# Will this change to a Trainium2 kernel pass its check?

The kernel runs 3 model parts in a row (lintf, moonenc, read2) on the 8 cores of one Trainium2 chip. It is written with Tile and Bass and kept as a source tree under src/, which a build step joins into one file. The check builds it, runs it in the instruction-level simulator with the race detector on, and compares the outputs with a reference. The source before the change passes.

## The change

~~~diff
--- a/src/lintf/norm1.py
+++ b/src/lintf/norm1.py
@@ -7,7 +7,7 @@
     pe, act, c = K.pe, K.act, K.c
     for n in ("g_a", "b_a", "g_m", "b_m"):
         pe.wait_ge(K.ring[N["l." + n] % RING], 16 * (N["l." + n] // RING + 1))
-    psum = banks.half(K.pairs, 3)
+    psum = banks.half(K.pairs, 5)
     vectors.turn(pe, c, psum, C.VEC, 4, C.D, 8).then_inc(K.vec, 1)
     act.wait_ge(K.vec, 1)
     vectors.out(act, c.cols[:, :32], psum, 4, 8).then_inc(K.vec, 1)
--- a/src/lintf/program.py
+++ b/src/lintf/program.py
@@ -16,13 +16,14 @@
     def spin(bank, count):
         warm.spin(K.pe, K.c.ident, banks.bank(K.pairs, bank), count)
     start(K)
-    spin(4, 9)
+    spin(4, 15)
+    norm1.rows(K)
+    norm1.turns(K, [0])
     norm1.columns(K)
-    spin(4, 4)
-    norm1.rows(K)
-    for i in range(3):
+    for i in (1, 2):
+        spin(7, 3)
         norm1.turns(K, [i])
-        spin(7, 3)
+    spin(7, 3)
     norm1.out_act(K, 0, range(8))
     project.sums(K, 0)
     project.elu_act(K, 0)
--- a/src/lintf/project.py
+++ b/src/lintf/project.py
@@ -18,6 +18,7 @@
     row = slice(C.ROW_QK, C.ROW_QK + 1)
     ones = K.c.ones[row, :].unsqueeze(1).to_broadcast([1, 3, P])
     if g == 0:
+        pe.wait_ge(K.vec, 2)
         for n in ("b_q", "b_k", "wq", "wk", "wv"):
             pe.wait_ge(K.ring[N["l." + n] % RING], 16 * (N["l." + n] // RING + 1))
     order = range(C.KB) if g == 0 else (4, 0, 5, 1, 6, 2, 7, 3)
~~~

## Review

The change moves the columns step after rows and the turns of tile 0 and moves its PSUM half from 3 to 5; it edits norm1.py, program.py and project.py in src/lintf. What do the rows, turns, columns and out_act functions in norm1.py wait on and increment?

~~~text
$ cat -n src/lintf/norm1.py | sed -n '1,70p'
1	from src.common import banks, mm, norm, vectors
2	from src.common.names import AF, OP
3	from src.common.stream import RING
4	from src.lintf import config as C
5	from src.order import N
6	def columns(K):
7	    pe, act, c = K.pe, K.act, K.c
8	    for n in ("g_a", "b_a", "g_m", "b_m"):
9	        pe.wait_ge(K.ring[N["l." + n] % RING], 16 * (N["l." + n] // RING + 1))
10	    psum = banks.half(K.pairs, 3)
11	    vectors.turn(pe, c, psum, C.VEC, 4, C.D, 8).then_inc(K.vec, 1)
12	    act.wait_ge(K.vec, 1)
13	    vectors.out(act, c.cols[:, :32], psum, 4, 8).then_inc(K.vec, 1)
14	def stats(K, i):
15	    dve, L, M, n = K.dve, K.l, K.lm, N[f"l.x{i}"]
16	    dve.wait_ge(K.ring[n % RING], 16 * (n // RING + 1))
17	    norm.moments(dve, L.st[:, i % 2], L.x[:, i, :], C.D).then_inc(M.dv1, 1)
18	def rows(K):
19	    dve, pool, act, L, M = K.dve, K.pool, K.act, K.l, K.lm
20	    stats(K, 0)
21	    for i in range(C.TILES):
22	        mv, mean, var, rstd = L.mv[:, i], L.mv[:, i, 0:1], L.mv[:, i, 1:2], L.rstd[:, i : i + 1]
23	        dve.wait_ge(M.dv1, max(4 * i, 1))
24	        dve.bn_aggr(mv, L.st[:, i % 2]).then_inc(M.dv1, 1)
25	        dve.wait_ge(M.dv1, 4 * i + 2)
26	        dve.tensor_scalar(var, var, C.EPS, None, OP.add).then_inc(M.dv1, 1)
27	        pool.wait_ge(M.dv1, 4 * i + 3)
28	        norm.inverse(pool, rstd, var, K.c.half[:]).then_inc(M.po1, 1)
29	        if i < 5:
30	            stats(K, i + 1)
31	        dve.wait_ge(M.po1, i + 1)
32	        if i < 3:
33	            norm.minus(dve, L.nmr[:, i : i + 1], mean, rstd).then_inc(M.dv1, 1)
34	            act.wait_ge(M.dv1, 4 * i + 5)
35	            norm.center_act(act, L.xh[:, i, :], L.x[:, i, :], L.nmr[:, i : i + 1], rstd).then_inc(M.ac1, 1)
36	        else:
37	            dve.wait_ge(M.pe1, i - 2)
38	            norm.center(dve, L.xh[:, i % 3, :], L.x[:, i, :], mean, rstd).then_inc(M.dv1, 1)
39	def turns(K, tiles):
40	    pe, L, M = K.pe, K.l, K.lm
41	    for i in tiles:
42	        if i < 3:
43	            pe.wait_ge(M.ac1, i + 1)
44	        else:
45	            pe.wait_ge(M.dv1, min(4 * i + 5, 24))
46	        x = L.xh[:, i % 3, :].rearrange("p (c j) -> p j c", j=8)
47	        for b in range(4):
48	            if i == 3:
49	                pe.wait_ge(M.ac1, 2 * b + 5)
50	            out = banks.half(K.pairs, b)[:, :768].rearrange("p (j i c) -> p j i c", j=2, i=3)
51	            last = mm.turn(pe, K.c.ident, [(out[:, j, i % 3, :], x[:, 2 * b + j, :]) for j in range(2)])
52	        last.then_inc(M.pe1, 1)
53	def block(K, g, j):
54	    c = K.c.cols
55	    src = banks.half(K.pairs, j // 2)[:, (j % 2) * C.HALF : (j % 2 + 1) * C.HALF]
56	    return K.l.hT[:, j, g * C.HALF : (g + 1) * C.HALF], src, c[:, C.G_A[j] : C.G_A[j] + 1], c[:, C.B_A[j] : C.B_A[j] + 1]
57	def out_act(K, g, blocks):
58	    act, M = K.act, K.lm
59	    act.wait_ge(K.vec, 2)
60	    act.wait_ge(M.pe1, 3 if g == 0 else 9)
61	    for j in blocks:
62	        dst, src, gain, bias = block(K, g, j)
63	        act.activation(dst, src, AF.Identity, scale=gain, bias=bias).then_inc(M.ac1, 1)
64	def out_dve(K, g, blocks):
65	    dve, M = K.dve, K.lm
66	    dve.wait_ge(K.vec, 2)
67	    dve.wait_ge(M.pe1, 9)
68	    for j in blocks:
69	        dst, src, gain, bias = block(K, g, j)
70	        dve.tensor_scalar(dst, src, gain, bias, OP.mult, OP.add).then_inc(M.dv1, 1)
~~~

norm1.py shows columns (lines 6-13) waiting on four rings and K.vec, rows (18-38) using dv1, po1, ac1, and turns writing halves 0 to 3 (line 50). In what order does program.py call these, and what surrounds them?

~~~text
$ cat -n src/lintf/program.py | sed -n '1,75p'
1	from src.common import banks, exchange, warm
2	from src.common.names import AF
3	from src.lintf import merge, mix, mlp, norm1, project
4	from src.moonenc import program as moonenc
5	from src.moonenc.project import tables
6	from src.read2 import fill
7	from src.read2.config import WINDOWS
8	def start(K):
9	    K.c.make(K.pool, K.made)
10	    K.pool.memset(K.l.va[:], 1.0).then_inc(K.made, 1)
11	    K.pool.memset(K.l.state[:], 0.0).then_inc(K.made, 1)
12	    exchange.credit(K.pool, K.lm.ready, K.lm.out_ready)
13	    K.c.picker(K.nc, K.made)
14	    K.pe.wait_ge(K.made, 3)
15	def run(K):
16	    def spin(bank, count):
17	        warm.spin(K.pe, K.c.ident, banks.bank(K.pairs, bank), count)
18	    start(K)
19	    spin(4, 9)
20	    norm1.columns(K)
21	    spin(4, 4)
22	    norm1.rows(K)
23	    for i in range(3):
24	        norm1.turns(K, [i])
25	        spin(7, 3)
26	    norm1.out_act(K, 0, range(8))
27	    project.sums(K, 0)
28	    project.elu_act(K, 0)
29	    norm1.turns(K, range(3, 6))
30	    spin(7, 3)
31	    norm1.out_act(K, 1, range(4))
32	    norm1.out_dve(K, 1, range(4, 8))
33	    project.elu_dve(K, 0)
34	    project.sums(K, 1)
35	    project.elu_act(K, 1)
36	    project.elu_dve(K, 1)
37	    tables(K)
38	    mix.scores(K, lambda count: spin(6, count))
39	    mix.masked(K)
40	    mix.states(K)
41	    mix.outputs(K, lambda count: spin(5, count))
42	    mix.divided(K)
43	    mix.turned(K, lambda count: spin(5, count))
44	    merge.columns(K)
45	    merge.residual(K)
46	    spin(5, 7)
47	    merge.sums(K)
48	    spin(5, 10)
49	    merge.normed(K)
50	    merge.turned(K)
51	    merge.spread(K)
52	    moonenc.prepare(K)
53	    K.act.preload_act_table(AF.Gelu_apprx_tanh)
54	    spin(4, 19)
55	    mlp.up(K, 0)
56	    mlp.up(K, 1)
57	    for i in (0, 1):
58	        mlp.down(K, i)
59	    mlp.send(K, 0)
60	    mlp.up(K, 2)
61	    mlp.up(K, 3)
62	    for i in (2, 3):
63	        mlp.down(K, i)
64	    mlp.send(K, 1)
65	    for i in (4, 5):
66	        mlp.down(K, i)
67	        mlp.send(K, i - 2)
68	    K.act.preload_act_table(AF.Exp)
69	    mlp.bias(K)
70	    mlp.total(K, 0)
71	    fill.window(K, WINDOWS[0])
72	    spin(4, 3)
73	    for p in (1, 2, 3):
74	        mlp.total(K, p)
75	    mlp.result(K)
~~~

program.py lines 19-26 show columns ahead of rows, with the spins on banks 4 and 7; after the change columns follows turns of tile 0. How do half and bank in src/common/banks.py map an index to PSUM?

~~~text
$ cat -n src/common/banks.py | sed -n '1,7p'
1	from src.common.names import BF, F32, P
2	def place(nc):
3	    return [nc.alloc_psum_tensor(f"pair{k}", [P, 2, 512], F32) for k in range(4)]
4	def bank(pairs, k):
5	    return pairs[k // 2][:, k % 2, :]
6	def half(pairs, k):
7	    return pairs[k // 2][:, k % 2, :].bitcast(BF)
~~~

The change also adds a wait on K.vec to project.sums for group 0. Which halves does src/lintf/project.py write, who reads them, and which counters does it wait for?

~~~text
$ cat -n src/lintf/project.py | sed -n '1,69p'
1	from src.common import banks
2	from src.common.names import AF, OP, P
3	from src.common.stream import RING
4	from src.lintf import config as C
5	from src.order import N
6	BANKS = ((4, 5, 6), (7, 4, 5))
7	def wait_block(K, g, j):
8	    if g == 0:
9	        K.pe.wait_ge(K.lm.ac1, 4 + j)
10	    elif j < 4:
11	        K.pe.wait_ge(K.lm.ac1, 16 + j)
12	    else:
13	        K.pe.wait_ge(K.lm.dv1, 21 + j)
14	def sums(K, g):
15	    pe, L, M = K.pe, K.l, K.lm
16	    q, k, v = (banks.bank(K.pairs, b)[:, : C.HALF] for b in BANKS[g])
17	    at = slice(g * C.HALF, (g + 1) * C.HALF)
18	    row = slice(C.ROW_QK, C.ROW_QK + 1)
19	    ones = K.c.ones[row, :].unsqueeze(1).to_broadcast([1, 3, P])
20	    if g == 0:
21	        for n in ("b_q", "b_k", "wq", "wk", "wv"):
22	            pe.wait_ge(K.ring[N["l." + n] % RING], 16 * (N["l." + n] // RING + 1))
23	    order = range(C.KB) if g == 0 else (4, 0, 5, 1, 6, 2, 7, 3)
24	    steps = [(j, s) for j in order for s in "qkv"] if g == 0 else [(j, s) for w in ("qk", "v") for j in order for s in w]
25	    for j, s in steps:
26	        start, stop = j == order[0], j == order[-1]
27	        if g == 1 and start and s != "q":
28	            pe.wait_ge(M.dv1, 29 if s == "k" else 30)
29	        if start and s != "v":
30	            out, at_row = (q, 0) if s == "q" else (k, P)
31	            pe.matmul(out.rearrange("p (i t) -> p i t", i=3), K.c.rows[row, at_row : at_row + P], ones, start=True, stop=False)
32	        if s == "q":
33	            wait_block(K, g, j)
34	            last = pe.matmul(q, L.wq[:, j, :], L.hT[:, j, at], start=False, stop=stop)
35	        elif s == "k":
36	            last = pe.matmul(k, L.wk[:, j, :], L.hT[:, j, at], start=False, stop=stop)
37	        else:
38	            for i in range(3):
39	                tok = slice(g * C.HALF + i * P, g * C.HALF + (i + 1) * P)
40	                last = pe.matmul(v[:, i * P : (i + 1) * P], L.hT[:, j, tok], L.wv[:, j, :], start=start and i == 0, stop=stop, skip_group_check=True)
41	        if stop:
42	            last.then_inc(M.pe1, 1)
43	def elu_act(K, g):
44	    act, L, M = K.act, K.l, K.lm
45	    for n in range(2):
46	        act.wait_ge(M.pe1, 4 + n if g == 0 else 10 + n)
47	        if g == 1:
48	            act.wait_ge(M.dv1, 29 + n)
49	        src = banks.bank(K.pairs, BANKS[g][n])[:, : C.HALF]
50	        act.activation(L.e[:, n, :], src, AF.Relu, scale=-1.0).then_inc(M.ac1, 1)
51	    for n in range(2):
52	        act.wait_ge(M.ac1, 12 + 8 * g + n)
53	        act.activation(L.e[:, n, :], L.e[:, n, :], AF.Exp, scale=-1.0).then_inc(M.ac1, 1)
54	def elu_dve(K, g):
55	    dve, L, M, c = K.dve, K.l, K.lm, K.c
56	    at = slice(g * C.HALF, (g + 1) * C.HALF)
57	    for n, out in enumerate((L.qT, L.kT)):
58	        dve.wait_ge(M.ac1, 14 + 8 * g + n)
59	        src = banks.bank(K.pairs, BANKS[g][n])[:, : C.HALF]
60	        dve.scalar_tensor_tensor(out[:, at], src, 1.0, L.e[:, n, :], OP.add, OP.max).then_inc(M.dv1, 1)
61	    dve.wait_ge(M.pe1, 6 if g == 0 else 12)
62	    dve.wait_ge(K.made, 9)
63	    if g == 0:
64	        dve.wait_ge(K.ring[N["l.b_v"] % RING], 16 * (N["l.b_v"] // RING + 1))
65	    src = banks.bank(K.pairs, BANKS[g][2])[:, : C.HALF].rearrange("p (i h e) -> p i h e", i=3, h=2)
66	    for h in range(2):
67	        bias = c.bv[:, 64 * h : 64 * h + 64].unsqueeze(1).to_broadcast([P, 3, 64])
68	        last = dve.tensor_tensor(L.va[:, 3 * g : 3 * g + 3, h, 0:64], src[:, :, h, :], bias, OP.add)
69	    last.then_inc(M.dv1, 1)
~~~

In norm1.py, K.vec is incremented at lines 11 and 13 and waited at lines 12, 59 and 66. Which other lines of src name the vec semaphore, and do they clear or increment it?

~~~text
$ grep -rnE '\bvec\b' src
src/schedule.py:24:    K.made, K.vec, K.end, K.end2, K.gone, K.gone2 = (tc.alloc_semaphore(n) for n in ("made", "vec", "end", "end2", "gone", "gone2"))
src/common/consts.py:12:        self.vec = z.put("vec", [P, 1024], BF)
src/common/vectors.py:3:    src = c.vec[at : at + n, :width].rearrange("v (p j) -> v j p", j=blocks)
src/moonenc/project.py:11:    pool.tensor_scalar(c.turn[:, 0], c.turn_raw[:], C.SCALE, None, OP.mult).then_inc(M.vec, 1)
src/moonenc/project.py:12:    pool.tensor_copy(c.turn[:, 1], c.turn_raw[:]).then_inc(M.vec, 1)
src/moonenc/project.py:40:    dve.wait_ge(T.vec, 2)
src/moonenc/plan.py:35:NAMES = ("peA", "acA", "dvA", "poA", "peB", "acB", "dvB", "sc", "mx", "ex", "tn", "evd", "eva", "va", "peC", "acC", "dvC", "poC", "vec")
src/moonenc/loads.py:15:            out[f"m.{n}{l}"] = c.vec[row : row + 1, : C.D], ins[n][l : l + 1, :]
src/moonenc/program.py:9:    K.pool.memset(K.m.hM[96:, 3, :], 1.0).then_inc(K.mm.vec, 1)
src/moonenc/program.py:11:        K.pool.wait_ge(K.mm.vec, 3 + n)
src/moonenc/program.py:12:        K.pool.memset(t[:], 0.0).then_inc(K.mm.vec, 1)
src/moonenc/program.py:19:    K.pool.sem_inc(T.vec, 1)
src/moonenc/program.py:21:        e.wait_ge(T.vec, 6)
src/read2/program.py:8:    K.pool.sem_inc(K.mm.vec, 1)
src/read2/program.py:10:        e.wait_ge(K.mm.vec, 7)
src/lintf/norm1.py:11:    vectors.turn(pe, c, psum, C.VEC, 4, C.D, 8).then_inc(K.vec, 1)
src/lintf/norm1.py:12:    act.wait_ge(K.vec, 1)
src/lintf/norm1.py:13:    vectors.out(act, c.cols[:, :32], psum, 4, 8).then_inc(K.vec, 1)
src/lintf/norm1.py:59:    act.wait_ge(K.vec, 2)
src/lintf/norm1.py:66:    dve.wait_ge(K.vec, 2)
src/lintf/mlp.py:23:        act.wait_ge(K.vec, 5)
src/lintf/merge.py:22:    vectors.turn(pe, c, gains, MC.VEC, 4, MC.D, MC.KB).then_inc(K.vec, 1)
src/lintf/merge.py:23:    act.wait_ge(K.vec, 3)
src/lintf/merge.py:24:    vectors.out(act, c.cols[:, C.B_UP : C.B_UP + 4], up, 1, 4).then_inc(K.vec, 1)
src/lintf/merge.py:25:    vectors.out(act, c.cols[: MC.KP, MC.GAIN : MC.GAIN + 16], gains, 4, MC.KB).then_inc(K.vec, 1)
src/lintf/loads.py:18:        out["l." + name] = _row(c.vec, C.VEC + n, ins[name])
src/lintf/loads.py:26:        "l.b_mup": _row(c.vec, C.VEC_UP, ins["b_mup"]),
~~~

half and bank share an index in banks.py, so half 5 is bank 5, the k bank of project.sums group 0, guarded by the added vec wait of 2. How does src/common/stream.py issue the ring loads and what do they wait for?

~~~text
$ cat -n src/common/stream.py | sed -n '1,13p'
1	RING = 16
2	def ring(tc):
3	    return [tc.alloc_semaphore(f"load{k}") for k in range(RING)]
4	def run(queue, K, names, numbers, loads):
5	    for name in names:
6	        if not isinstance(name, str):
7	            marks, semaphore, count = name
8	            queue.wait_ge(getattr(getattr(K, marks), semaphore), count)
9	            continue
10	        n = numbers[name]
11	        if n >= RING:
12	            queue.wait_ge(K.ring[n % RING], 16 * (n // RING))
13	        queue.dma_start(*loads[name]).then_inc(K.ring[n % RING], 16)
~~~

project.py line 6 gives banks 4, 5, 6 to group 0, and bank 4 is spun at program.py line 19 before. What order do src/schedule.py lines build, and which waits and semaphores gate the loads?

~~~text
$ cat -n src/schedule.py | sed -n '1,80p'
1	from types import SimpleNamespace
2	from src import order
3	from src.common import banks, exchange, stream
4	from src.common.consts import Consts
5	from src.common.names import AF, BF
6	from src.lintf import loads as lintf_loads
7	from src.lintf import program as lintf
8	from src.lintf.plan import Marks as LintfMarks
9	from src.lintf.plan import Plan as LintfPlan
10	from src.moonenc import loads as moonenc_loads
11	from src.moonenc import program as moonenc
12	from src.moonenc.plan import Marks as MoonencMarks
13	from src.moonenc.plan import Plan as MoonencPlan
14	from src.read2 import fill
15	from src.read2 import loads as read2_loads
16	from src.read2 import program as read2
17	from src.read2.config import FILL
18	from src.read2.plan import Marks as Read2Marks
19	from src.read2.plan import Plan as Read2Plan
20	def setup(tc, ins):
21	    nc = tc.nc
22	    K = SimpleNamespace(tc=tc, nc=nc, pe=nc.tensor, act=nc.scalar, dve=nc.vector, pool=nc.gpsimd, sp=nc.sync)
23	    K.pairs, K.ring, K.c = banks.place(nc), stream.ring(tc), Consts(nc)
24	    K.made, K.vec, K.end, K.end2, K.gone, K.gone2 = (tc.alloc_semaphore(n) for n in ("made", "vec", "end", "end2", "gone", "gone2"))
25	    K.l, K.lm = LintfPlan(nc), LintfMarks(tc)
26	    K.m, K.mm = MoonencPlan(nc, K.l.y), MoonencMarks(tc)
27	    K.r, K.rm = Read2Plan(nc, K.m.y), Read2Marks(tc)
28	    K.ins = {n: {k[len(n) + 1 :]: v for k, v in ins.items() if k.startswith(n + "_")} for n in ("lintf", "moonenc", "read2")}
29	    return K
30	def weights(K):
31	    loads = lintf_loads.loads(K.l, K.c, K.ins["lintf"]) | moonenc_loads.loads(K.m, K.c, K.ins["moonenc"]) | read2_loads.loads(K.r, K.ins["read2"])
32	    stream.run(K.act, K, order.EARLY, order.N, loads)
33	    stream.run(K.sp, K, order.FIRST, order.N, loads)
34	    pid = K.sp.partition_id()
35	    loads |= lintf_loads.own(K.l, K.ins["lintf"], pid) | moonenc_loads.own(K.c, K.ins["moonenc"], pid)
36	    stream.run(K.sp, K, order.OWN + order.REST, order.N, loads)
37	def spread_results(K, y0, y1):
38	    K.pool.wait_ge(K.rm.land_h2, 16)
39	    exchange.gather(K.pool, y0[:, :, :], K.l.y[:], K.rm.land_y0, K.rm.sent, "R p f -> S R p f")
40	    exchange.gather(K.pool, y1[:, :, :], K.m.y[:], K.rm.land_y1, K.rm.sent, "R p f -> S R p f")
41	    K.sp.wait_ge(K.rm.land_y0, 16)
42	    K.sp.wait_ge(K.rm.land_y1, 16)
43	    K.sp.sem_inc(K.gone, 1)
44	def placed(K):
45	    own = [getattr(K.r, n) for n in K.r.READOUT]
46	    found = []
47	    for plan in (K.c, K.l, K.m, K.r):
48	        for v in vars(plan).values():
49	            found += v if isinstance(v, list) else list(v.values()) if isinstance(v, dict) else [v]
50	    found = [t for t in found if hasattr(t, "alloc_name") and all(t is not o for o in own)]
51	    both = [K.c.ident, K.r.h2A, K.r.tab, K.r.tabT, K.r.tab4, *K.pairs]
52	    results = [K.l.y, K.m.y]
53	    layers = [t[:] for t in found + K.pairs if all(t is not y for y in results)]
54	    return layers, [t[:] for t in results], [t[:] for t in own + both if t is not K.r.finA]
55	def run(tc, ins, outs):
56	    K = setup(tc, ins)
57	    nc = tc.nc
58	    y = [nc.dram_tensor(f"y{n}_all", [8, 96, width], BF) for n, width in ((0, 1024), (1, 416))]
59	    layers, results, readout_only = placed(K)
60	    with tc.tile_critical(name="layers", done={(K.end, 1): layers, (K.gone, 1): [t[:, :, :] for t in y] + results}):
61	        K.act.preload_act_table(AF.Exp)
62	        weights(K)
63	        lintf.run(K)
64	        moonenc.run(K)
65	        read2.enter(K)
66	        fill.wait_all(K, K.pool, len(FILL))
67	        K.pool.sem_inc(K.end, 1)
68	        spread_results(K, *y)
69	    for n in range(2):
70	        nc.sync.dma_start(outs[n].rearrange("(i s r) c -> s i r c", s=8, r=16), y[n][:, :, :].rearrange("s (i r) c -> s i r c", r=16))
71	    tc.no_sync_barrier()
72	    with tc.tile_critical(name="readout", done={(K.end2, 1): readout_only, (K.gone2, 1): [K.r.finA[:]]}):
73	        read2.leave(K)
74	        K.sp.wait_ge(K.rm.land_fin, 16)
75	        K.sp.sem_inc(K.gone2, 1)
76	        for n, sends in (("qkv0", 2), ("qkv1", 2), ("mix0", 1), ("mix1", 1)):
77	            K.pool.wait_ge(getattr(K.mm, "out_" + n), 16 * sends)
78	        K.pool.wait_ge(K.rm.sent, 16 * 10)
79	        K.pool.sem_inc(K.end2, 1)
80	    nc.sync.dma_start(outs[2][:, :], K.r.finA[:])
~~~

stream.py lines 11-13 gate load n on the ring's earlier load. What is the load order number of each name in src/order.py, and where do g_a, the x tiles and the weights stand?

~~~text
$ cat -n src/order.py | sed -n '1,17p'
1	EARLY = ("l.g_a", "l.b_a", "l.g_m", "l.b_m")
2	FIRST = (
3	    "l.x0", "l.x1", "l.x2", "l.x3", "l.x4", "l.x5", "l.b_q", "l.b_k", "l.wq", "l.wk", "l.wv", "l.b_v",
4	    "l.b_o", "l.wo0", "l.wo1", "l.b_mup", "l.wu", "l.wd", "l.b_mdown",
5	    "m.g_a0", "m.g_m0", "m.g_a1", "m.g_m1", "m.b_dn",
6	)
7	OWN = ("l.xo", "m.cos", "m.sin")
8	REST = (
9	    ("lm", "land_mix", 16), ("lm", "out_mix", 16), "m.up0", "m.b_up0",
10	    ("lm", "land_h3", 16), ("lm", "out_h", 64), "r.tab0", "m.wq0", "m.wk0", "m.wv0",
11	    ("lm", "land_p3", 16), ("lm", "out_p", 64), "m.wo0", "r.tab1",
12	    ("mm", "land_qkv0", 16), ("mm", "out_qkv0", 32), "m.dn0", "m.wq1", "m.wk1", "m.wv1",
13	    ("mm", "land_mix0", 16), ("mm", "out_mix0", 16), "r.tab2", ("mm", "peC", 3), "m.wo1", ("mm", "peC", 8), "m.up1", "m.b_up1",
14	    ("mm", "land_qkv1", 16), ("mm", "out_qkv1", 32), "m.dn1", "r.tab3",
15	    ("mm", "land_mix1", 16), ("mm", "out_mix1", 16), "r.tab4", "r.tab5", "r.gate", "r.up", "r.wd", "r.g_m", "r.g_out",
16	)
17	N = {name: n for n, name in enumerate(EARLY + FIRST + OWN + tuple(x for x in REST if isinstance(x, str)))}
~~~

b_o (number 16) may raise ring 0 before the later columns wait. merge.py lines 22-25 increment K.vec and write other columns of c.cols. What orders merge.columns after the waits for 2, and which banks do its transposes use?

~~~text
$ cat -n src/lintf/merge.py | sed -n '1,80p'
1	from src.common import banks, exchange, mm, norm, vectors
2	from src.common.names import AF, OP
3	from src.common.stream import RING
4	from src.lintf import config as C
5	from src.moonenc import config as MC
6	from src.order import N
7	def residual(K):
8	    pe, L, c = K.pe, K.l, K.c
9	    pe.wait_ge(K.lm.ac2, 7)
10	    for n in ("xo", "b_o"):
11	        pe.wait_ge(K.ring[N["l." + n] % RING], 16 * (N["l." + n] // RING + 1))
12	    for n in range(2):
13	        at = slice(512 * n, 512 * n + 512)
14	        pairs = [(c.ones[0:1, :96], c.rows[C.ROW_O : C.ROW_O + 1, at]), (c.ident[:96, :96], L.xo[:, at])]
15	        mm.chain(pe, banks.bank(K.pairs, n)[:96, :], pairs, stop=False)
16	def columns(K):
17	    pe, act, c = K.pe, K.act, K.c
18	    for n in ("l.b_mup", "m.g_a0", "m.g_m0", "m.g_a1", "m.g_m1"):
19	        pe.wait_ge(K.ring[N[n] % RING], 16 * (N[n] // RING + 1))
20	    up, gains = banks.half(K.pairs, 6)[:, :8], banks.half(K.pairs, 7)[: MC.KP, :16]
21	    vectors.turn(pe, c, up, C.VEC_UP, 1, 512, 4)
22	    vectors.turn(pe, c, gains, MC.VEC, 4, MC.D, MC.KB).then_inc(K.vec, 1)
23	    act.wait_ge(K.vec, 3)
24	    vectors.out(act, c.cols[:, C.B_UP : C.B_UP + 4], up, 1, 4).then_inc(K.vec, 1)
25	    vectors.out(act, c.cols[: MC.KP, MC.GAIN : MC.GAIN + 16], gains, 4, MC.KB).then_inc(K.vec, 1)
26	def sums(K):
27	    pe, L, M = K.pe, K.l, K.lm
28	    pe.wait_ge(M.land_mix, 16)
29	    for n in ("wo0", "wo1"):
30	        pe.wait_ge(K.ring[N["l." + n] % RING], 16 * (N["l." + n] // RING + 1))
31	    for n in range(2):
32	        at = slice(512 * n, 512 * n + 512)
33	        mm.chain(pe, banks.bank(K.pairs, n)[:96, :], [(L.mixA[:, r, :], L.wo[:, r, at]) for r in range(8)], start=False).then_inc(M.pe3, 1)
34	def normed(K):
35	    dve, act, pool, L, M = K.dve, K.act, K.pool, K.l, K.lm
36	    half = [banks.bank(K.pairs, n)[:96, :] for n in range(2)]
37	    st, mv, rstd, nmr = L.st[:96, 0], L.mv[:96, 0], L.rstd[:96, 0:1], L.nmr[:96, 0:1]
38	    for n in range(2):
39	        dve.wait_ge(M.pe3, 1 + n)
40	        last = norm.moments(dve, st[:, n : n + 1], half[n], 512)
41	    last.then_inc(M.dv3, 1)
42	    dve.wait_ge(M.dv3, 1)
43	    dve.bn_aggr(mv, st).then_inc(M.dv3, 1)
44	    dve.wait_ge(M.dv3, 2)
45	    dve.tensor_scalar(mv[:, 1:2], mv[:, 1:2], C.EPS, None, OP.add).then_inc(M.dv3, 1)
46	    pool.wait_ge(M.dv3, 3)
47	    norm.inverse(pool, rstd, mv[:, 1:2], K.c.half[:96]).then_inc(M.po3, 1)
48	    dve.wait_ge(M.po3, 1)
49	    norm.minus(dve, nmr, mv[:, 0:1], rstd).then_inc(M.dv3, 1)
50	    norm.center(dve, L.xh2[:, :512], half[0], mv[:, 0:1], rstd).then_inc(M.dv3, 1)
51	    act.wait_ge(M.dv3, 4)
52	    norm.center_act(act, L.xh2[:, 512:], half[1], nmr, rstd).then_inc(M.ac3, 1)
53	def turned(K):
54	    pe, act, dve, L, M, c = K.pe, K.act, K.dve, K.l, K.lm, K.c.cols
55	    pe.wait_ge(M.dv3, 5)
56	    pe.wait_ge(M.ac3, 1)
57	    x = L.xh2[:].rearrange("p (c j) -> p j c", j=8)
58	    for n, blocks in enumerate((range(5), range(5, 8))):
59	        out = banks.half(K.pairs, 2 + n)
60	        mm.turn(pe, K.c.ident, [(out[:, (j % 5) * 96 : (j % 5 + 1) * 96], x[:, j, :]) for j in blocks]).then_inc(M.pe3, 1)
61	    dve.wait_ge(M.pe3, 3)
62	    act.wait_ge(M.pe3, 4)
63	    for j in range(8):
64	        src = banks.half(K.pairs, 2 + j // 5)[:, (j % 5) * 96 : (j % 5 + 1) * 96].rearrange("p (i r) -> p i r", r=16)
65	        gain, bias = c[:, C.G_M[j] : C.G_M[j] + 1], c[:, C.B_M[j] : C.B_M[j] + 1]
66	        if j < 5:
67	            dve.tensor_scalar(L.h2[:, :, j, :], src, gain, bias, OP.mult, OP.add).then_inc(M.dv3, 1)
68	        else:
69	            act.activation(L.h2[:, :, j, :], src, AF.Identity, scale=gain, bias=bias).then_inc(M.ac3, 1)
70	    act.wait_ge(M.dv3, 5)
71	    for n in range(2):
72	        act.activation(L.x2[:, 512 * n : 512 * n + 512], banks.bank(K.pairs, n)[:96, :], AF.Copy).then_inc(M.ac3, 1)
73	def spread(K):
74	    pool, L, M = K.pool, K.l, K.lm
75	    pool.wait_ge(M.dv3, 10)
76	    pool.wait_ge(M.ac3, 4)
77	    for p, (i, n) in enumerate(C.PIECES):
78	        dst = L.h2A[:, 1024 * i : 1024 * (i + n)].rearrange("p (s f) -> p s f", s=8)
79	        src = L.h2[:, i : i + n].rearrange("p i j r -> p (i j r)")
80	        exchange.gather(pool, dst, src, getattr(M, f"land_h{p}"), M.out_h, "R p f -> S p R f")
~~~

Hazards: bank 5 shared with project.sums, c.cols read before norm1.py line 13, waits cycling between PE, DVE and ACT, and vec or ring counts overtaken. Which src/lintf lines address banks, and does another use bank 5 before sums?

~~~text
$ grep -rnE 'banks\.(bank|half)|pairs\[|BANKS|spin' src/lintf
src/lintf/norm1.py:10:    psum = banks.half(K.pairs, 3)
src/lintf/norm1.py:50:            out = banks.half(K.pairs, b)[:, :768].rearrange("p (j i c) -> p j i c", j=2, i=3)
src/lintf/norm1.py:55:    src = banks.half(K.pairs, j // 2)[:, (j % 2) * C.HALF : (j % 2 + 1) * C.HALF]
src/lintf/mix.py:4:def scores(K, spin):
src/lintf/mix.py:7:    out = banks.half(K.pairs, 4)
src/lintf/mix.py:15:                out = banks.bank(K.pairs, b + h)[:, at : at + P]
src/lintf/mix.py:19:    spin(1)
src/lintf/mix.py:24:        src = banks.bank(K.pairs, n)[:, : tiles * P].rearrange("p (i t) -> p i t", t=P)
src/lintf/mix.py:31:    act.activation(L.ktok[:].rearrange("p c e -> p (c e)"), banks.half(K.pairs, 4)[:, : 5 * P], AF.Copy).then_inc(M.ac2, 1)
src/lintf/mix.py:36:            out = banks.bank(K.pairs, bank)[:, (s - slots[0]) * 130 : (s - slots[0] + 1) * 130]
src/lintf/mix.py:40:        src = banks.bank(K.pairs, bank)[:, : len(slots) * 130].rearrange("p (s e) -> p s e", e=130)
src/lintf/mix.py:44:def outputs(K, spin):
src/lintf/mix.py:50:            out = banks.bank(K.pairs, 7 if g == 0 else 4)[:, (i % 3) * 130 : (i % 3 + 1) * 130]
src/lintf/mix.py:58:    spin(1)
src/lintf/mix.py:64:        out = banks.bank(K.pairs, 7 if g == 0 else 4)[:, :390].rearrange("p (i h e) -> p i h e", i=3, h=2)
src/lintf/mix.py:72:def turned(K, spin):
src/lintf/mix.py:76:        out = banks.half(K.pairs, g)
src/lintf/mix.py:78:        spin(2)
src/lintf/mlp.py:17:        acc = banks.bank(K.pairs, 4 + g % 3)
src/lintf/mlp.py:38:    acc = banks.bank(K.pairs, DOWN[i % 3])[:, : C.NEXT]
src/lintf/mlp.py:59:    mm.chain(pe, banks.bank(K.pairs, 2)[:96, : C.NEXT], [(c.ones[row, :96], c.rows[row, : C.NEXT])], stop=False)
src/lintf/mlp.py:66:    m = mm.chain(pe, banks.bank(K.pairs, 2)[:96, : C.NEXT], pairs, start=False, stop=last)
src/lintf/mlp.py:73:    dve.tensor_tensor(L.y[:, : C.NEXT], banks.bank(K.pairs, 2)[:96, : C.NEXT], L.x2[:, : C.NEXT], OP.add).then_inc(M.y, 1)
src/lintf/project.py:6:BANKS = ((4, 5, 6), (7, 4, 5))
src/lintf/project.py:16:    q, k, v = (banks.bank(K.pairs, b)[:, : C.HALF] for b in BANKS[g])
src/lintf/project.py:49:        src = banks.bank(K.pairs, BANKS[g][n])[:, : C.HALF]
src/lintf/project.py:59:        src = banks.bank(K.pairs, BANKS[g][n])[:, : C.HALF]
src/lintf/project.py:65:    src = banks.bank(K.pairs, BANKS[g][2])[:, : C.HALF].rearrange("p (i h e) -> p i h e", i=3, h=2)
src/lintf/merge.py:15:        mm.chain(pe, banks.bank(K.pairs, n)[:96, :], pairs, stop=False)
src/lintf/merge.py:20:    up, gains = banks.half(K.pairs, 6)[:, :8], banks.half(K.pairs, 7)[: MC.KP, :16]
src/lintf/merge.py:33:        mm.chain(pe, banks.bank(K.pairs, n)[:96, :], [(L.mixA[:, r, :], L.wo[:, r, at]) for r in range(8)], start=False).then_inc(M.pe3, 1)
src/lintf/merge.py:36:    half = [banks.bank(K.pairs, n)[:96, :] for n in range(2)]
src/lintf/merge.py:59:        out = banks.half(K.pairs, 2 + n)
src/lintf/merge.py:64:        src = banks.half(K.pairs, 2 + j // 5)[:, (j % 5) * 96 : (j % 5 + 1) * 96].rearrange("p (i r) -> p i r", r=16)
src/lintf/merge.py:72:        act.activation(L.x2[:, 512 * n : 512 * n + 512], banks.bank(K.pairs, n)[:96, :], AF.Copy).then_inc(M.ac3, 1)
src/lintf/late.py:13:        acc = banks.bank(K.pairs, C.LATE[u][0])[:, : C.LATE_N]
src/lintf/late.py:37:        acc = banks.bank(K.pairs, 2 * pair + n)[:96, : C.LATE_N]
src/lintf/program.py:16:    def spin(bank, count):
src/lintf/program.py:17:        warm.spin(K.pe, K.c.ident, banks.bank(K.pairs, bank), count)
src/lintf/program.py:19:    spin(4, 9)
(50 lines in all)
~~~

norm1.py uses ac1, pe1, dv1 and po1 to order tiles, and the wait on pe1 at line 37 could block DVE. Which lines of src name these four counters, so that other increments can be ruled out?

~~~text
$ grep -rnE '\b(pe1|ac1|dv1|po1)\b' src
src/lintf/norm1.py:17:    norm.moments(dve, L.st[:, i % 2], L.x[:, i, :], C.D).then_inc(M.dv1, 1)
src/lintf/norm1.py:23:        dve.wait_ge(M.dv1, max(4 * i, 1))
src/lintf/norm1.py:24:        dve.bn_aggr(mv, L.st[:, i % 2]).then_inc(M.dv1, 1)
src/lintf/norm1.py:25:        dve.wait_ge(M.dv1, 4 * i + 2)
src/lintf/norm1.py:26:        dve.tensor_scalar(var, var, C.EPS, None, OP.add).then_inc(M.dv1, 1)
src/lintf/norm1.py:27:        pool.wait_ge(M.dv1, 4 * i + 3)
src/lintf/norm1.py:28:        norm.inverse(pool, rstd, var, K.c.half[:]).then_inc(M.po1, 1)
src/lintf/norm1.py:31:        dve.wait_ge(M.po1, i + 1)
src/lintf/norm1.py:33:            norm.minus(dve, L.nmr[:, i : i + 1], mean, rstd).then_inc(M.dv1, 1)
src/lintf/norm1.py:34:            act.wait_ge(M.dv1, 4 * i + 5)
src/lintf/norm1.py:35:            norm.center_act(act, L.xh[:, i, :], L.x[:, i, :], L.nmr[:, i : i + 1], rstd).then_inc(M.ac1, 1)
src/lintf/norm1.py:37:            dve.wait_ge(M.pe1, i - 2)
src/lintf/norm1.py:38:            norm.center(dve, L.xh[:, i % 3, :], L.x[:, i, :], mean, rstd).then_inc(M.dv1, 1)
src/lintf/norm1.py:43:            pe.wait_ge(M.ac1, i + 1)
src/lintf/norm1.py:45:            pe.wait_ge(M.dv1, min(4 * i + 5, 24))
src/lintf/norm1.py:49:                pe.wait_ge(M.ac1, 2 * b + 5)
src/lintf/norm1.py:52:        last.then_inc(M.pe1, 1)
src/lintf/norm1.py:60:    act.wait_ge(M.pe1, 3 if g == 0 else 9)
src/lintf/norm1.py:63:        act.activation(dst, src, AF.Identity, scale=gain, bias=bias).then_inc(M.ac1, 1)
src/lintf/norm1.py:67:    dve.wait_ge(M.pe1, 9)
src/lintf/norm1.py:70:        dve.tensor_scalar(dst, src, gain, bias, OP.mult, OP.add).then_inc(M.dv1, 1)
src/lintf/mix.py:6:    pe.wait_ge(M.dv1, 33)
src/lintf/mix.py:33:    pe.wait_ge(M.dv1, 34)
src/lintf/project.py:9:        K.pe.wait_ge(K.lm.ac1, 4 + j)
src/lintf/project.py:11:        K.pe.wait_ge(K.lm.ac1, 16 + j)
src/lintf/project.py:13:        K.pe.wait_ge(K.lm.dv1, 21 + j)
src/lintf/project.py:28:            pe.wait_ge(M.dv1, 29 if s == "k" else 30)
src/lintf/project.py:42:            last.then_inc(M.pe1, 1)
src/lintf/project.py:46:        act.wait_ge(M.pe1, 4 + n if g == 0 else 10 + n)
src/lintf/project.py:48:            act.wait_ge(M.dv1, 29 + n)
src/lintf/project.py:50:        act.activation(L.e[:, n, :], src, AF.Relu, scale=-1.0).then_inc(M.ac1, 1)
src/lintf/project.py:52:        act.wait_ge(M.ac1, 12 + 8 * g + n)
src/lintf/project.py:53:        act.activation(L.e[:, n, :], L.e[:, n, :], AF.Exp, scale=-1.0).then_inc(M.ac1, 1)
src/lintf/project.py:58:        dve.wait_ge(M.ac1, 14 + 8 * g + n)
src/lintf/project.py:60:        dve.scalar_tensor_tensor(out[:, at], src, 1.0, L.e[:, n, :], OP.add, OP.max).then_inc(M.dv1, 1)
src/lintf/project.py:61:    dve.wait_ge(M.pe1, 6 if g == 0 else 12)
src/lintf/project.py:69:    last.then_inc(M.dv1, 1)
src/lintf/plan.py:43:NAMES = ("pe1", "ac1", "dv1", "po1", "pe2", "ac2", "dv2", "pe3", "ac3", "dv3", "po3", "up", "hid", "dn", "pd", "pa", "sm", "bp", "bd", "ba", "bs", "y", "ready", "out_ready", "out_mix", "out_h", "out_p", "out_b")
~~~

The greps show lintf writing bank 5 first in project.sums. Columns touches none of pe1, ac1, dv1, po1, so those counts stand. The vec wait of 2 orders the bank 5 copy before sums. Does the changed kernel pass the check?

## Verdict

1. The change moves columns from before rows to after tile 0's turn, moves its transposes from bank 3 to bank 5, shifts spins, and adds a PE wait for vec 2 in project.sums group 0.
2. Bank 5: half and bank share an index (banks.py 4-7). Before, bank 3 was reused by turns after ac1, which followed the copy on ACT. Now turns write banks 0-3, spins 4 and 7, and sums writes bank 5 as k. Its vec wait of 2 is reached by PE's transposes (norm1.py 11) and ACT's copy (13), so overwrite and bank conflict are closed.
3. Counts: the next vec increment is in merge.columns on PE, after sums; no other increment reaches 2.
4. Blocking: turn 0 needs ac1 1, which needs dv1 5; DVE at tile 3 needs pe1 1, given by turn 0 ahead of columns. Columns waits for loads that have no gate (schedule.py 32). ACT's vec wait follows its three centers, so no cycle.
5. c.cols: out_act and out_dve wait for vec 2; merge.turned reads later on the same engines.
6. Rings: load 16 waits for ring 0 at 16 (stream.py 12), so the 16 comes from g_a first.
7. It passes.

Forecast: passes.

## The check

~~~text
tile_stack_lintf_moonenc_read2.py: 41 modules, 1688 lines
Relative error of output 0 in the simulator: 3.094e-03
Relative error of output 1 in the simulator: 3.559e-03
Relative error of output 2 in the simulator: 8.780e-03
1 passed
~~~

## What the pass rests on

The changed kernel passed. The added vec wait likely carries less than thought: project.py line 33 (before the change) waits for ac1 4 before k is written, and ACT raises that after its vec wait of 2. The bank choice has no such cover. With bank 3 restored alone, what does the check report?

The choice of bank 5 keeps columns away from banks 0-3, which hold tile 0's transposes when columns runs. In bank 3, columns overwrites elements 0-31 of tile 0's slot, which out_act later reads. ACT's copy of columns also shares bank 3 with PE's turns 1 and 2: these wait for ac1 2 and 3, both raised before the copy on ACT, so nothing orders copy and turns. The race detector should report a PSUM bank conflict; without such a report output 0 should be wrong.

~~~diff
--- a/src/lintf/norm1.py
+++ b/src/lintf/norm1.py
@@ -7,7 +7,7 @@
     pe, act, c = K.pe, K.act, K.c
     for n in ("g_a", "b_a", "g_m", "b_m"):
         pe.wait_ge(K.ring[N["l." + n] % RING], 16 * (N["l." + n] // RING + 1))
-    psum = banks.half(K.pairs, 5)
+    psum = banks.half(K.pairs, 3)
     vectors.turn(pe, c, psum, C.VEC, 4, C.D, 8).then_inc(K.vec, 1)
     act.wait_ge(K.vec, 1)
     vectors.out(act, c.cols[:, :32], psum, 4, 8).then_inc(K.vec, 1)
~~~

The build should succeed; the run should stop with the race detector's PsumBankConflict on bank 3 (pair1) between ACT's copy of columns and a PE transpose of turn 1 or 2, before outputs are compared.

~~~text
tile_stack_lintf_moonenc_read2.py: 41 modules, 1688 lines
E   concourse.bass_interp.WorkerRaceCondition: Worker process crashed during simulation: 1 (exit code 1), 2 (exit code 1), 3 (exit code 1), 4 (exit code 1), 5 (exit code 1), 6 (exit code 1), 7 (exit code 1), 8 (exit code 1)
E   Worker 1 raised bass_rust.PsumBankConflict: PSUM bank conflict (core 0): Activation READ(pair1) and the earlier PE WRITE(pair1) both use PSUM bank 3, partitions 0-31, and nothing orders them: the earlier instruction is PE instruction #42 and engine Activation is only synchronized with PE instructions through #31. Two engines may not access one 2048-byte PSUM bank within the same 32-partition quadrant at the same time, reads included and whether or not their bytes overlap (here partitions 0-127 on PE and 0-127 on Activation): the bank is one single-ported RAM per partition and the hardware does not arbitrate. On trn2 the NEFF runs to completion and NRT reports TRAINIUM_NC_ERROR_TYPE_PSUM_COLLISION (NRT_EXEC_COMPLETED_WITH_ERR, code 1004), a colliding read can return corrupted data and a colliding Activation or DVE write is mostly dropped; measured for every pairing of a PE write, an Activation read or write and a DVE read or write in one block, clean across quadrants and across banks. Order the two with a semaphore wait, or put them on different banks. (neuron-cc's scheduler fence
E   Prior Instruction I-462 :  PE Matmult out=[dt.bfloat16@pair1_set+1536:[[2048, 128], [1, 128]]] in=[dt.bfloat16@timed_kernel/c_ident_94_set:[[128, 128], [1, 128]], dt.bfloat16@timed_kernel/l_xh_106_set+1031:[[3072, 128], [8, 128]]] start_tensor_calc=True stop_tensor_calc=True is_transpose=True tile_size=(128, 128) tile_position=(0, 0)  update:S[l_pe1]++1 layer=timed_kernel
E   Current Instruction I-450 : ACT Activation wait:S[vec]>=1 out=[dt.float32@timed_kernel/c_cols_100_set:[[64, 128], [1, 32]]] in=[dt.bfloat16@pair1_set+1024:[[2048, 128], [1, 32]], 0, 1, 0] func=ActivationFunctionType.Copy  update:S[vec]++1 layer=timed_kernel
E   Prior WRITE AP: PhysicalAccessPattern(ap=[[2048, 128], [1, 128]], offset=1536, dtype=dt.bfloat16, dynamic_ap_info=None, memref='pair1', memsetref='pair1_set', shape_register=None, bass_ap=None)
E   Current READ AP: PhysicalAccessPattern(ap=[[2048, 128], [1, 32]], offset=1024, dtype=dt.bfloat16, dynamic_ap_info=None, memref='pair1', memsetref='pair1_set', shape_register=None, bass_ap=None)
E   Prior Instruction Traceback:
E     File "test_sim_stack_lintf_moonenc_read2.py", line 1161, in test_tile_stack_lintf_moonenc_read2
E       _rtest()
E     File "test_sim_stack_lintf_moonenc_read2.py", line 867, in test_tile_stack_lintf_moonenc_read2
E       _ret = tile_stack_lintf_moonenc_read2_kernel(tc, ins, outs)
E     File "src/main.py:12, in tile_stack_lintf_moonenc_read2_kernel
E       schedule__run(tc, ins, outs)
E     File "src/schedule.py:63, in schedule__run
E       lintf_program__run(K)
E     File "src/lintf/program.py:25, in lintf_program__run
E       lintf_norm1__turns(K, [i])
E     File "src/lintf/norm1.py:51, in lintf_norm1__turns
E       last = common_mm__turn(pe, K.c.ident, [(out[:, j, i % 3, :], x[:, 2 * b + j, :]) for j in range(2)])
E     File "src/common/mm.py:9, in common_mm__turn
E       last = pe.transpose(out, src, ident[:rows, :rows])
E   Current Instruction Traceback:
E     File "test_sim_stack_lintf_moonenc_read2.py", line 1161, in test_tile_stack_lintf_moonenc_read2
E       _rtest()
E     File "test_sim_stack_lintf_moonenc_read2.py", line 867, in test_tile_stack_lintf_moonenc_read2
E       _ret = tile_stack_lintf_moonenc_read2_kernel(tc, ins, outs)
E     File "src/main.py:12, in tile_stack_lintf_moonenc_read2_kernel
E       schedule__run(tc, ins, outs)
E     File "src/schedule.py:63, in schedule__run
E       lintf_program__run(K)
E     File "src/lintf/program.py:22, in lintf_program__run
E       lintf_norm1__columns(K)
E     File "src/lintf/norm1.py:13, in lintf_norm1__columns
E       common_vectors__out(act, c.cols[:, :32], psum, 4, 8).then_inc(K.vec, 1)
E     File "src/common/vectors.py:12, in common_vectors__out
E       return act.activation(cols.rearrange("p (j v) -> p j v", v=n), src, common_names__AF.Copy)
E   (The other workers' errors are in this exception's `raised`, and on stderr.)
1 failed
~~~

## Why

The changed kernel passes with columns (src/lintf/norm1.py) in PSUM bank 5, while turns writes banks 0 to 3. Columns now follows rows, so ACT's copy comes after the three centers, and the ac1 waits of turns 1 and 2 no longer hold PE behind that copy. Putting back bank 3 alone made the run fail with PsumBankConflict: ACT's copy read pair1 with nothing ordering it against PE's transpose of tile 1. Bank 5 is next written as k in project.sums; the added wait for vec 2 and the ac1 wait in wait_block both put that write after the copy, and no run isolates either.

The source before the change, with bank 3 and the copy ahead of the centers that raise ac1 for turns 0 to 2, passes; in these runs bank 3 failed with it behind them, while bank 5 held with it behind.

Read before the verdict: src/lintf/norm1.py:1-70, src/lintf/program.py:1-75, src/common/banks.py:1-7, src/lintf/project.py:1-69, src/common/stream.py:1-13, src/schedule.py:1-80, src/order.py:1-17, src/lintf/merge.py:1-80.
